# Will this change to a Trainium2 kernel pass its check?

The kernel runs 3 model parts in a row (persimmon, moonl, qwen317) on the 8 cores of one Trainium2 chip. It is written with Tile and Bass and kept as a source tree under src/, which a build step joins into one file. The check builds it, runs it in the instruction-level simulator with the race detector on, and compares the outputs with a reference. The source before the change passes.

## The change

~~~diff
--- a/src/common/consts.py
+++ b/src/common/consts.py
@@ -16,13 +16,21 @@
         self.eps = {eps: ctx.tile("eps", [P, 1], F32) for eps in (1e-5, 1e-6)}
     def first(self, ctx):
         nc = ctx.nc
-        nc.scalar.preload_act_table_set("natural_log_exp_and_others")
-        for eps, tile in self.eps.items():
-            nc.vector.memset(tile[:], eps)
+        rows = ctx.tile("vec_rows", [ROWS, P], BF)
+        self.at, n = {}, 0
+        for name, count in VECTORS:
+            small(ctx, rows[n : n + count, :], ctx.ins[name].rearrange("(k p) -> k p", p=P))
+            self.at[name] = n
+            n += count
         nc.gpsimd.memset(self.ident[:], 1.0)
         nc.gpsimd.affine_select(self.ident[:], self.ident[:], pattern=[[-1, P]], compare_op=ALU.is_equal,
                                 fill=0.0, base=0, channel_multiplier=1)
-        self._vectors(ctx)
+        for eps, tile in self.eps.items():
+            nc.vector.memset(tile[:], eps)
+        turned = ctx.mem.bank("vecT", [P, ROWS], BF, 7)
+        nc.tensor.transpose(turned[:], rows[:], self.ident[:ROWS, :ROWS])
+        nc.vector.tensor_copy(self.vec[:], turned[:])
+        nc.scalar.preload_act_table_set("natural_log_exp_and_others")
     def rest(self, ctx):
         nc = ctx.nc
         nc.vector.memset(self.ones[:], 1.0)
@@ -36,16 +44,6 @@
         nc.gpsimd.memset(self.pick_i[:], 0.0)
         for i in range(6):
             nc.gpsimd.tensor_copy(self.pick_i[:, i, OWN * i : OWN * i + OWN], self.pick[:])
-    def _vectors(self, ctx):
-        rows = ctx.tile("vec_rows", [ROWS, P], BF)
-        self.at, n = {}, 0
-        for name, count in VECTORS:
-            small(ctx, rows[n : n + count, :], ctx.ins[name].rearrange("(k p) -> k p", p=P))
-            self.at[name] = n
-            n += count
-        turned = ctx.mem.bank("vecT", [P, ROWS], BF, 7)
-        ctx.nc.tensor.transpose(turned[:], rows[:], self.ident[:ROWS, :ROWS])
-        ctx.nc.vector.tensor_copy(self.vec[:], turned[:])
     def col(self, name, k):
         n = self.at[name] + k
         return self.vec[:, n : n + 1]
--- a/src/common/exchange.py
+++ b/src/common/exchange.py
@@ -1,4 +1,6 @@
-from src.common.types import BF, GROUP, OWN
+from concourse import mybir
+from concourse.replica_groups import get_cc_xor_peer_info
+from src.common.types import BF, CORES, GROUP, OWN
 class Exchange:
     def __init__(self, ctx, outs, stream=None):
         self.ctx = ctx
@@ -24,9 +26,22 @@
     with Exchange(ctx, [out]) as ex:
         return ex.scatter(out, in_, pattern, **sizes)
 def publish(ctx, n, mine, tiles):
-    whole = ctx.nc.dram_tensor(f"whole_{n}", [tiles, 8, OWN, mine.shape[-1]], BF)
+    tc, nc = ctx.tc, ctx.nc
+    whole = nc.dram_tensor(f"whole_{n}", [tiles, CORES, OWN, mine.shape[-1]], BF)
     flat = whole[:, :, :, :].rearrange("i r j f -> (i r j) f")
-    with Exchange(ctx, [flat], stream="publish") as ex:
-        ex.gather(flat, mine, "R (i j) f -> S (i R j) f", j=OWN)
-    return ctx.nc.gpsimd.dma_start(out=ctx.outs[n][:, :], in_=flat)
+    with tc.collective(replica_groups=GROUP, shared_outs=[flat], sems=1, stream="publish") as cc:
+        (got,) = cc.sems
+        for arm in tc.SwitchCoreId([mybir.EngineType.Pool], n=128):
+            rank = arm.logical % CORES
+            own = whole[:, rank, :, :].rearrange("i j f -> (i j) f") if tiles == 1 else whole[:, rank, :, :]
+            if rank:
+                peer = get_cc_xor_peer_info(arm.logical, rank)
+                cc.remote_dma(own, mine, remote_sem=got, pid=peer.peer_pid, routing_id=peer.peer_routing_id,
+                              dma_engine_mask=peer.peer_dma_mask)
+            else:
+                total = sum(bin(get_cc_xor_peer_info(arm.logical + r, r).peer_dma_mask).count("1") for r in range(1, CORES))
+                cc.wait_entry_barrier(synchronizes=[flat])
+                nc.gpsimd.dma_start(out=own, in_=mine)
+                cc.wait_inc(got, total, acquire=[flat])
+                nc.gpsimd.dma_start(out=ctx.outs[n][:, :], in_=flat)
 
--- a/src/common/places.py
+++ b/src/common/places.py
@@ -20,7 +20,8 @@
     "w_up": (8, *(W + 88.5 + 8 * m for m in range(4))),
     "w_down": (8, W, W + 8, W + 16, W + 120.5),
     "h_all": (6, *(A + 6 * k for k in range(4))),
-    "x_ln": (4, A + 56.5), "n1": (4, A + 47), "h_own": (3, A + 51.5),
+    "x_ln": (4, A + 56.5), "n1": (4, A + 48), "h_own": (3, A + 52),
+    "h_in": (6, *(A + 24 + 6 * k for k in range(4))),
     "qkT": (6, A + 24), "v": (3, A + 30), "sq": (2, A + 33, A + 35), "qn": (2, A + 37, A + 39), "turned": (1, A + 41, A + 42),
     "tmp": (2, A + 43, A + 45), "p": (1.5, A + 47, A + 48.5, A + 50), "pT": (1.5, A + 51.5, A + 53, A + 54.5),
     "one": (1 / 32, *(A + 56 + i / 32 for i in range(16))), "mix_out": (3, A + 56.5), "mix_in": (3, A + 59.5),
@@ -32,18 +33,18 @@
 MOONL = {
     "m_w_q": (54, W + 24), "m_w_kv": (10.5, W + 78),
     "m_w_lift": (18, W + 88.5), "m_w_kT": (9, W + 106.5),
-    "m_w_o": (12, W, W + 12, W + 116),
+    "m_w_o": (12, W, W + 12, A + 39),
     "m_w_gu": (24, W + 24), "m_w_down": (12, W + 48),
-    "m_n1": (3, A + 39), "m_h": (2, A + 42), "m_lat_own": (1, A + 44), "m_lat": (5, A), "m_latT": (5, A + 5),
-    "m_qT": (2, A + 10), "m_rot": (1.5, A + 12), "m_t1": (3, A + 13.5), "m_t2": (3, A + 45), "m_rotT": (1, A + 48),
+    "m_n1": (3, W + 115.5), "m_h": (2, W + 118.5), "m_lat_own": (1, W + 120.5), "m_lat": (5, A), "m_latT": (5, A + 5),
+    "m_qT": (2, A + 10), "m_rot": (1.5, A + 12), "m_t1": (3, A + 13.5), "m_t2": (3, W + 121.5), "m_rotT": (1, W + 124.5),
     "m_qL": (5.75, A + 32), "m_p": (1.25, A + 56, A + 57.25, A + 58.5), "m_pT": (2, A + 18, A + 20), "m_mixL": (5.75, A + 24),
-    "m_mixT": (2, A + 30), "m_one": (1 / 32, *(A + 49 + i / 32 for i in range(16))), "m_sq": (1, A + 50),
+    "m_mixT": (2, A + 30), "m_one": (1 / 32, *(A + 55 + i / 32 for i in range(16))), "m_sq": (1, A + 38),
     "m_x3": (6, A + 32), "m_n3": (3, A + 39), "m_h3": (2, A + 42), "m_h3_all": (5, *(W + 88.5 + 5 * k for k in range(3))),
     "m_hid": (5, A + 44), "m_th": (1.25, A + 10, A + 11.25), "m_gate": (1.25, A + 12.5, A + 13.75),
     "m_part": (3, A + 55, A + 58), "m_arrived": (3, A, A + 3, A + 6, A + 16, A + 19), "m_y1": (3, W + 116),
 }
 QWEN = {
-    "k_past": (4, W + 106.5, W + 110.5), "v_past": (16, W),
+    "k_past": (4, W + 106.5, W + 110.5, W + 84, A + 10), "v_past": (16, W),
     "kT": (8, W + 16, A + 24), "q_w_qkv": (16, W + 60), "q_w_o": (8, W + 76),
     "q_y1": (3, W + 119), "q_x": (4, W + 24), "q_n": (4, W + 28), "q_part": (4, W + 32), "q_arrived": (4, W + 36), "q_y2": (4, W + 40),
     "q_sq": (2, W + 44), "q_h": (2, W + 46), "q_one": (0.125, W + 122), "q_u": (1, W + 122.25), "q_t": (1, W + 123.25),
--- a/src/common/stream.py
+++ b/src/common/stream.py
@@ -16,6 +16,6 @@
         for k in range(0, count, step or count):
             last = min(k + (step or count), count)
             self.load(tile[:, k:last, :], view[:, k:last, :])
-def small(ctx, out, in_):
-    return ctx.nc.gpsimd.dma_start(out=out, in_=in_)
+def small(ctx, out, in_, queue="scalar"):
+    return getattr(ctx.nc, queue).dma_start(out=out, in_=in_)
 
--- a/src/persimmon/attention.py
+++ b/src/persimmon/attention.py
@@ -5,7 +5,7 @@
 from src.persimmon import config as c
 from src.persimmon import heads, qkv
 from src.persimmon.ln1 import STEP
-BEHIND, AHEAD = 2, 2
+BEHIND, AHEAD = 2, 3
 def scores(ctx, plan, i, h, ring):
     nc, n = ctx.nc, 128 * (i + 1)
     pair, lo = h // 2, 64 * (h % 2)
@@ -45,7 +45,8 @@
             evac.copy(ctx, plan.v[:, project.i, :], project.v[:], on="act")
     turned = {}
     with ctx.tc.manual_schedule(engines={mybir.EngineType.PE}):
-        first = [qkv.Project(ctx, plan, i, *rings) for i, rings in enumerate(((ps_qk, ps_v), (Banks(ctx, "qk", [2]), Banks(ctx, "v", [3]))))]
+        more = [(Banks(ctx, "qk", [bank]), Banks(ctx, "v", [bank + 1])) for bank in (2, 4)]
+        first = [qkv.Project(ctx, plan, i, *rings) for i, rings in enumerate([(ps_qk, ps_v), *more])]
         for k in range(0, c.KT, STEP):
             for project in first:
                 for of_v in range(2):
--- a/src/persimmon/down.py
+++ b/src/persimmon/down.py
@@ -1,10 +1,12 @@
+from concourse import mybir
 from src.common import evac
 from src.common.arena import Banks
 from src.common.exchange import Exchange
 from src.common.types import ALU, BF, CORES, F32, OWN, P
 from src.persimmon import config as c
 CHUNKS = c.WIDTH // 512
-def chunk(ctx, plan, a, ring):
+MIDWAY = 3
+def chunk(ctx, plan, a, ring, midway):
     part = ctx.tile("part", [P, c.TILES, 512], BF)
     for i in range(c.TILES):
         y = ring.next([P, 512], F32)
@@ -12,6 +14,8 @@
             ctx.nc.tensor.matmul(y[:], plan.hid[:, k, i].rearrange("p r j -> p (r j)"), plan.w_down[a][:, k, :],
                                  start=k == 0, stop=k == c.HT - 1)
         evac.copy(ctx, part[:, i, :], y[:])
+        if i == MIDWAY:
+            midway()
     return part
 def collect(ctx, plan, a, ring):
     nc, n, cols = ctx.nc, c.MY_TOKENS, slice(512 * a, 512 * a + 512)
@@ -24,13 +28,13 @@
     plan.arrived = [ctx.tile("arrived", [P, c.TILES, 512], BF) for _ in range(CHUNKS)]
     plan.y = ctx.tile("y0", [c.MY_TOKENS, c.WIDTH], BF)
     ring, sums = Banks(ctx, "down", [0, 1, 2, 3]), Banks(ctx, "sum", [4, 5])
-    with Exchange(ctx, [t[:] for t in plan.arrived]) as ex:
+    def finish(a):
+        if a >= 0:
+            collect(ctx, plan, a, sums)
+            done(a)
+    with Exchange(ctx, [t[:] for t in plan.arrived]) as ex, ctx.tc.manual_schedule(engines={mybir.EngineType.PE}):
         for a in range(CHUNKS):
-            part = chunk(ctx, plan, a, ring)
+            part = chunk(ctx, plan, a, ring, lambda: finish(a - 1))
             ex.scatter(plan.arrived[a][:], part[:], "R (S j) i f -> S (R j) i f", j=OWN)
-            if a:
-                collect(ctx, plan, a - 1, sums)
-                done(a - 1)
-        collect(ctx, plan, CHUNKS - 1, sums)
-        done(CHUNKS - 1)
+    return lambda: finish(CHUNKS - 1)
 
--- a/src/persimmon/heads.py
+++ b/src/persimmon/heads.py
@@ -39,6 +39,6 @@
         nc.gpsimd.tensor_tensor(o4[:, a, :, 32:64], q4[:, a, :, 32:64], wide(plan.table, 32, 64)[:, a], ALU.mult)
         nc.vector.tensor_tensor(t[:, a, :, 0:16], q4[:, a, :, 16:32], wide(plan.swing, 0, 16)[:, a], ALU.mult)
         nc.vector.tensor_tensor(t[:, a, :, 16:32], q4[:, a, :, 0:16], wide(plan.swing, 16, 32)[:, a], ALU.mult)
-        nc.vector.tensor_tensor(o4[:, a, :, 0:32], u[:, a], t[:, a], ALU.add)
+        nc.gpsimd.tensor_tensor(o4[:, a, :, 0:32], u[:, a], t[:, a], ALU.add)
     return out
 
--- a/src/persimmon/ln1.py
+++ b/src/persimmon/ln1.py
@@ -14,7 +14,13 @@
     own, ring = ctx.tile("h_own", [P, c.KT, n], BF), Banks(ctx, "turn1", [6, 7])
     turn.with_gain(ctx, ring, rows, lambda k: own[:, k, :], "persimmon_g_a", "persimmon_b_a", step=STEP)
     plan.h = [ctx.tile("h_all", [P, STEP, CORES, n], BF) for _ in range(c.KT // STEP)]
-    with Exchange(ctx, [h[:] for h in plan.h]) as ex:
-        for k, h in enumerate(plan.h):
-            plan.h_arrived = ex.gather(h[:], own[:, STEP * k : STEP * k + STEP, :], "R p k t -> S p k R t")
+    arrived = [ctx.tile("h_in", [P, CORES, STEP * n], BF) for _ in plan.h]
+    with Exchange(ctx, [h[:] for h in arrived]) as ex:
+        for k, h in enumerate(arrived):
+            plan.h_arrived = ex.gather(h[:], own[:, STEP * k : STEP * k + STEP, :].rearrange("p k t -> p (k t)"))
+    for h, got in zip(plan.h, arrived):
+        by_feature = got[:].rearrange("p r (k t) -> p k r t", t=n)
+        for a in range(STEP):
+            engine = (nc.vector, nc.vector, nc.scalar, nc.gpsimd)[a]
+            (engine.copy if engine is nc.scalar else engine.tensor_copy)(h[:, a], by_feature[:, a])
 
--- a/src/persimmon/ln2.py
+++ b/src/persimmon/ln2.py
@@ -1,7 +1,7 @@
 from src.common import evac, norms, turn
 from src.common.arena import Banks
 from src.common.exchange import Exchange
-from src.common.types import ALU, BF, CORES, F32, P
+from src.common.types import ACT, ALU, BF, CORES, F32, P
 from src.persimmon import config as c
 STEP = 4
 def norm(ctx, plan):
@@ -11,9 +11,13 @@
     norms.moments(ctx, [y[:] for y in plan.x1_ps], n, per, mv)
     norms.inverse_root(ctx, st[:n, 26:27], mv[:, 1:2], c.EPS)
     rows, plan.x1 = ctx.tile("n2", [n, c.WIDTH], BF), ctx.tile("x1", [n, c.WIDTH], F32)
+    nc.vector.tensor_scalar(st[:n, 27:28], mv[:, 0:1], st[:n, 26:27], -1.0, ALU.mult, ALU.mult)
     for k, y in enumerate(plan.x1_ps):
         cols = slice(512 * k, 512 * k + 512)
-        nc.vector.tensor_scalar(rows[:, cols], y[:], mv[:, 0:1], st[:n, 26:27], ALU.subtract, ALU.mult)
+        if k % 2:
+            nc.scalar.activation(rows[:, cols], y[:], ACT.Identity, bias=st[:n, 27:28], scale=st[:n, 26:27])
+        else:
+            nc.vector.tensor_scalar(rows[:, cols], y[:], mv[:, 0:1], st[:n, 26:27], ALU.subtract, ALU.mult)
     for k, y in enumerate(plan.x1_ps):
         nc.scalar.copy(plan.x1[:, 512 * k : 512 * k + 512], y[:])
     return rows
--- a/src/qwen317/loads.py
+++ b/src/qwen317/loads.py
@@ -45,9 +45,9 @@
     raw = ctx.tile("q_raw", [c.ROWS, 4, c.HEAD], BF)
     for n, name in enumerate(("cos", "sin")):
         for half in range(2):
-            small(ctx, raw[:, n, 64 * half : 64 * half + 64], ctx.ins[f"qwen317_{name}"].broadcast_to([c.ROWS, 64]))
+            small(ctx, raw[:, n, 64 * half : 64 * half + 64], ctx.ins[f"qwen317_{name}"].broadcast_to([c.ROWS, 64]), "gpsimd")
     for n, name in enumerate(("g_qn", "g_kn")):
-        small(ctx, raw[:, 2 + n, :], ctx.ins[f"qwen317_{name}"].unsqueeze(0).broadcast_to([c.ROWS, c.HEAD]))
+        small(ctx, raw[:, 2 + n, :], ctx.ins[f"qwen317_{name}"].unsqueeze(0).broadcast_to([c.ROWS, c.HEAD]), "gpsimd")
     for n, factor in enumerate((c.SCALE, 1.0)):
         nc.vector.scalar_tensor_tensor(plan.table[:, n, 0, :], raw[:, 0, :], factor, raw[:, 2 + n, :], ALU.mult, ALU.mult)
         for half in range(2):
--- a/src/schedule.py
+++ b/src/schedule.py
@@ -39,21 +39,22 @@
     up.run(ctx, plan)
     m_loads.lift(ctx, after)
     m_loads.turn_lift(ctx, after)
-    down.run(ctx, plan, lambda a: moonl_begins(ctx, plan, after, a))
+    return down.run(ctx, plan, lambda a: moonl_begins(ctx, plan, after, a))
 def moonl_begins(ctx, before, plan, a):
     plan.y0 = before.y
     if a < latent.CHUNKS:
         latent.squares(ctx, plan, a)
     if a == latent.CHUNKS - 1:
         latent.norm(ctx, plan)
-def moonl(ctx, plan, after):
+def moonl(ctx, plan, after, finish_before):
     m_loads.o(ctx, plan)
     latent.project(ctx, plan)
     query.run(ctx, plan)
+    finish_before()
     ctx.stream.hold(plan.lat_arrived)
+    keys = [q_loads.keys(ctx, quarter) for quarter in range(4)]
     m_loads.mlp(ctx, plan)
     q_loads.weights(ctx, after)
-    keys = [q_loads.keys(ctx, quarter) for quarter in range(2)]
     latent.turn_all(ctx, plan)
     m_attention.run(ctx, plan)
     m_attention.lift(ctx, plan)
@@ -61,8 +62,6 @@
     ring = Banks(ctx, "kT", [2, 3])
     for quarter in range(4):
         q_loads.turn_keys(ctx, after, quarter, keys[quarter], ring)
-        if quarter < 2:
-            keys.append(q_loads.keys(ctx, quarter + 2))
     ctx.stream.hold(plan.hg_arrived)
     q_loads.values(ctx, after)
     q_loads.tables(ctx, after)
@@ -80,7 +79,7 @@
     out.run(ctx, plan)
 def run(ctx):
     first, second, third = Persimmon(), Moonl(), Qwen()
-    persimmon(ctx, first, second)
-    sums = moonl(ctx, second, third)
+    finish = persimmon(ctx, first, second)
+    sums = moonl(ctx, second, third, finish)
     qwen(ctx, second, third, sums)
 
~~~

## Review

The diff moves many tiles in src/common/places.py, among them m_n1, m_h, m_lat_own, m_t2, m_rotT, m_w_o, m_sq, k_past and the new h_in. Which offsets and sizes do the tables give before the change, and which other tiles lie at the new offsets?

~~~text
$ cat -n src/common/places.py | sed -n '1,75p'
1	SBUF_KB = 207.5
2	W, A = 16.5, 145.0
3	def _const(byte, size):
4	    return (size / 1024, byte / 1024)
5	CONST = {
6	    "ident": _const(0, 256), "mask": _const(256, 256), "ones": _const(512, 256), "pick": _const(768, 32),
7	    "vec": _const(800, 480), "eps": (32 / 1024, 1280 / 1024, 1312 / 1024), "own16": _const(1344, 32), "own": _const(1376, 192),
8	    "source": _const(1568, 64), "vec_rows": _const(1632, 256), "pick_i": _const(2848, 1152),
9	    "stats": (160 / 1024, *((1888 + 160 * i) / 1024 for i in range(6))),
10	    "rows": _const(4000, 4096),
11	    "x_own": _const(8096, 4096),
12	    "q_raw": _const(8096, 1024),
13	    "table": _const(12192, 3072), "swing": _const(15264, 1536),
14	    "m_turn_k": _const(12192, 512), "m_turn_q": _const(12704, 512), "m_cs": _const(13216, 256),
15	    "q_table": _const(13472, 2048), "of_batch": _const(15520, 1024),
16	}
17	PERSIMMON = {
18	    "w_qkv": (24, W),
19	    "w_o": (16, *(W + 24 + 16 * a for a in range(4))),
20	    "w_up": (8, *(W + 88.5 + 8 * m for m in range(4))),
21	    "w_down": (8, W, W + 8, W + 16, W + 120.5),
22	    "h_all": (6, *(A + 6 * k for k in range(4))),
23	    "x_ln": (4, A + 56.5), "n1": (4, A + 47), "h_own": (3, A + 51.5),
24	    "qkT": (6, A + 24), "v": (3, A + 30), "sq": (2, A + 33, A + 35), "qn": (2, A + 37, A + 39), "turned": (1, A + 41, A + 42),
25	    "tmp": (2, A + 43, A + 45), "p": (1.5, A + 47, A + 48.5, A + 50), "pT": (1.5, A + 51.5, A + 53, A + 54.5),
26	    "one": (1 / 32, *(A + 56 + i / 32 for i in range(16))), "mix_out": (3, A + 56.5), "mix_in": (3, A + 59.5),
27	    "cs": (0.5, A + 33), "gains": (0.5, A + 35),
28	    "x1": (8, A + 24), "n2": (4, A + 32), "h2": (3, A + 36), "h2_all": (6, *(A + 6 * k for k in range(4))),
29	    "hid": (12, A + 39), "relu": (1.5, A + 51, A + 52.5, A + 54), "y0": (4, A + 51),
30	    "part": (6, A + 56, A + 32), "arrived": (6, *(A + 6 * a for a in range(4))),
31	}
32	MOONL = {
33	    "m_w_q": (54, W + 24), "m_w_kv": (10.5, W + 78),
34	    "m_w_lift": (18, W + 88.5), "m_w_kT": (9, W + 106.5),
35	    "m_w_o": (12, W, W + 12, W + 116),
36	    "m_w_gu": (24, W + 24), "m_w_down": (12, W + 48),
37	    "m_n1": (3, A + 39), "m_h": (2, A + 42), "m_lat_own": (1, A + 44), "m_lat": (5, A), "m_latT": (5, A + 5),
38	    "m_qT": (2, A + 10), "m_rot": (1.5, A + 12), "m_t1": (3, A + 13.5), "m_t2": (3, A + 45), "m_rotT": (1, A + 48),
39	    "m_qL": (5.75, A + 32), "m_p": (1.25, A + 56, A + 57.25, A + 58.5), "m_pT": (2, A + 18, A + 20), "m_mixL": (5.75, A + 24),
40	    "m_mixT": (2, A + 30), "m_one": (1 / 32, *(A + 49 + i / 32 for i in range(16))), "m_sq": (1, A + 50),
41	    "m_x3": (6, A + 32), "m_n3": (3, A + 39), "m_h3": (2, A + 42), "m_h3_all": (5, *(W + 88.5 + 5 * k for k in range(3))),
42	    "m_hid": (5, A + 44), "m_th": (1.25, A + 10, A + 11.25), "m_gate": (1.25, A + 12.5, A + 13.75),
43	    "m_part": (3, A + 55, A + 58), "m_arrived": (3, A, A + 3, A + 6, A + 16, A + 19), "m_y1": (3, W + 116),
44	}
45	QWEN = {
46	    "k_past": (4, W + 106.5, W + 110.5), "v_past": (16, W),
47	    "kT": (8, W + 16, A + 24), "q_w_qkv": (16, W + 60), "q_w_o": (8, W + 76),
48	    "q_y1": (3, W + 119), "q_x": (4, W + 24), "q_n": (4, W + 28), "q_part": (4, W + 32), "q_arrived": (4, W + 36), "q_y2": (4, W + 40),
49	    "q_sq": (2, W + 44), "q_h": (2, W + 46), "q_one": (0.125, W + 122), "q_u": (1, W + 122.25), "q_t": (1, W + 123.25),
50	    "q_qkv": (0.75, W + 124.25), "q_qm": (1, W + 125), "q_p": (1, W + 126), "q_pT": (0.25, W + 127), "q_fresh": (0.0625, W + 127.25),
51	    "q_mix": (0.0625, W + 127.5),
52	}
53	PLACES = CONST | PERSIMMON | MOONL | QWEN
~~~

The tables show the offsets: the third m_w_o moves from W + 116 onto A + 39, where hid lies, and m_lat_own at W + 120.5 falls in the fourth w_down. The diff also defers finish(3) of src/persimmon/down.py past latent.project. What do latent.squares, norm and project in src/moonl/latent.py need, and what is CHUNKS?

~~~text
$ cat -n src/moonl/latent.py | sed -n '1,75p'
1	from src.common import evac, exchange, norms, rotary, turn
2	from src.common.arena import Banks
3	from src.common.types import ACT, AX, BF, F32, OWN, P
4	from src.moonl import config as c
5	CHUNKS = c.WIDTH // 512
6	def squares(ctx, plan, a):
7	    n = c.MY_TOKENS
8	    if a == 0:
9	        plan.one = ctx.tile("m_one", [P, 8], F32)
10	    sq = ctx.tile("m_sq", [n, 512], BF)
11	    ctx.nc.scalar.activation(sq[:], plan.y0[:n, 512 * a : 512 * a + 512], ACT.Square, accum_out=plan.one[:n, a : a + 1])
12	def norm(ctx, plan):
13	    nc, n, one = ctx.nc, c.MY_TOKENS, plan.one
14	    nc.vector.reduce_sum(one[:n, 3:4], one[:n, 0:CHUNKS], axis=AX.X)
15	    norms.inverse_root(ctx, one[:n, 4:5], one[:n, 3:4], c.EPS, 1.0 / c.WIDTH)
16	    rows = ctx.tile("m_n1", [n, c.WIDTH], BF)
17	    nc.vector.tensor_scalar_mul(rows[:], plan.y0[:n, : c.WIDTH], one[:n, 4:5])
18	    plan.h = ctx.tile("m_h", [P, c.KT, n], BF)
19	    turn.with_gain(ctx, Banks(ctx, "m_turn", [6, 7]), rows, lambda k: plan.h[:, k, :], "moonl_g_a")
20	def project(ctx, plan):
21	    nc, n, one = ctx.nc, c.MY_TOKENS, ctx.tile("m_one", [P, 8], F32)
22	    ps = Banks(ctx, "m_kv", [0]).next([n, c.LAT + c.ROT], F32)
23	    for k in range(c.KT):
24	        nc.tensor.matmul(ps[:], plan.h[:, k, :], plan.w_kv[:, k, :], start=k == 0, stop=k == c.KT - 1)
25	    sq = ctx.tile("m_sq", [n, 512], BF)
26	    nc.scalar.activation(sq[:, : c.LAT], ps[:, : c.LAT], ACT.Square, accum_out=one[:n, 0:1])
27	    norms.inverse_root(ctx, one[:n, 1:2], one[:n, 0:1], c.EPS, 1.0 / c.LAT)
28	    own = ctx.tile("m_lat_own", [n, 512], BF)
29	    plan.t1, plan.t2 = ctx.tile("m_t1", [n, c.HEADS, c.ROT], F32), ctx.tile("m_t2", [n, c.HEADS, c.ROT], F32)
30	    rotary.turn(ctx, [own[:, lo : lo + 64].unsqueeze(1) for lo in (384, 448)], ps[:, c.LAT :].unsqueeze(1), plan.turn_k,
31	                plan.t1[:, 0:1, :], plan.t2[:, 0:1, :])
32	    nc.vector.tensor_scalar_mul(own[:, : c.LAT], ps[:, : c.LAT], one[:n, 1:2])
33	    plan.lat = ctx.tile("m_lat", [P, c.TILES, 512], BF)
34	    plan.lat_arrived = exchange.gather(ctx, plan.lat[:], own[:], "R (i j) f -> S (R j) i f", j=OWN)
35	def turn_all(ctx, plan):
36	    plan.latT, ring = ctx.tile("m_latT", [P, c.LT + 1, c.TOKENS], BF), Banks(ctx, "m_latT", [6, 7])
37	    for k in range(c.LT + 1):
38	        ps = ring.next([P, c.TOKENS], BF)
39	        for i in range(c.TILES):
40	            ctx.nc.tensor.transpose(ps[:, 128 * i : 128 * i + 128], plan.lat[:, i, 128 * k : 128 * k + 128], ctx.const.ident[:])
41	        evac.copy(ctx, plan.latT[:, k, :], ps[:], ctx.const.col("moonl_g_c", k) if k < c.LT else None)
~~~

The placement tables give fixed offsets but no rule for sharing them. Where do the tile and bank mechanisms of the arena lie, and what offset and tag do they give a new tile?

~~~text
$ grep -rnE '.*' src/common/arena.py
1:from contextlib import ExitStack
2:from src.common.places import PLACES, SBUF_KB
3:KB = 1024
4:BANK = 2 * KB
5:SIZE = {"bfloat16": 2, "float32": 4}
6:class Arena:
7:    def __init__(self, tc):
8:        self.stack, self.count, self.turns = ExitStack(), 0, {}
9:        self.sb = self.stack.enter_context(tc.sbuf_pool(name="arena", bufs=1))
10:        self.ps = self.stack.enter_context(tc.psum_pool(name="banks", bufs=1))
11:    def _tag(self, name):
12:        self.count += 1
13:        return f"{name}_{self.count}"
14:    def tile(self, name, shape, dtype):
15:        size, *slots = PLACES[name]
16:        turn = self.turns[name] = self.turns.get(name, -1) + 1
17:        offset, need = int(slots[turn % len(slots)] * KB), SIZE[dtype.name]
18:        for n in shape[1:]:
19:            need *= n
20:        assert need <= size * KB and offset + need <= SBUF_KB * KB and offset % 32 == 0, (name, need, size, offset)
21:        return self.sb.tile(shape, dtype, name=name, tag=self._tag(name), offset=offset)
22:    def bank(self, name, shape, dtype, bank):
23:        return self.ps.tile(shape, dtype, name=name, tag=self._tag(name), offset=bank * BANK)
24:    def close(self):
25:        self.stack.close()
26:class Banks:
27:    def __init__(self, ctx, name, banks):
28:        self.mem, self.name, self.banks, self.turn = ctx.mem, name, list(banks), 0
29:    def next(self, shape, dtype):
30:        bank = self.banks[self.turn % len(self.banks)]
31:        self.turn += 1
32:        return self.mem.bank(self.name, shape, dtype, bank)
~~~

CHUNKS in src/moonl/latent.py is the width over 512, not yet known, and the arena gives every tile a fixed offset with a fresh tag. From the publish hunk: how did Exchange in src/common/exchange.py set semaphores and counts before the change?

~~~text
$ cat -n src/common/exchange.py | sed -n '1,40p'
1	from src.common.types import BF, GROUP, OWN
2	class Exchange:
3	    def __init__(self, ctx, outs, stream=None):
4	        self.ctx = ctx
5	        self.block = ctx.tc.collective(replica_groups=GROUP, shared_outs=outs, sems=len(outs), stream=stream)
6	    def __enter__(self):
7	        self.handle, self.sent = self.block.__enter__(), 0
8	        return self
9	    def __exit__(self, *error):
10	        return self.block.__exit__(*error)
11	    def _send(self, out, in_, **pattern):
12	        cc, sem = self.handle, self.handle.sems[self.sent]
13	        self.sent += 1
14	        inc = cc.remote_dma_broadcast_einops(out, in_, remote_sem=sem, **pattern)
15	        return cc.wait_inc(sem, inc, acquire=[out])
16	    def gather(self, out, in_, pattern="R p f -> S p R f", **sizes):
17	        return self._send(out, in_, repeat=pattern, sizes=sizes or None)
18	    def scatter(self, out, in_, pattern="R p S f -> S p R f", **sizes):
19	        return self._send(out, in_, rearrange=pattern, sizes=sizes or None)
20	def gather(ctx, out, in_, pattern="R p f -> S p R f", **sizes):
21	    with Exchange(ctx, [out]) as ex:
22	        return ex.gather(out, in_, pattern, **sizes)
23	def scatter(ctx, out, in_, pattern="R p S f -> S p R f", **sizes):
24	    with Exchange(ctx, [out]) as ex:
25	        return ex.scatter(out, in_, pattern, **sizes)
26	def publish(ctx, n, mine, tiles):
27	    whole = ctx.nc.dram_tensor(f"whole_{n}", [tiles, 8, OWN, mine.shape[-1]], BF)
28	    flat = whole[:, :, :, :].rearrange("i r j f -> (i r j) f")
29	    with Exchange(ctx, [flat], stream="publish") as ex:
30	        ex.gather(flat, mine, "R (i j) f -> S (i R j) f", j=OWN)
31	    return ctx.nc.gpsimd.dma_start(out=ctx.outs[n][:, :], in_=flat)
~~~

The arena lines do not show how a collective counts arrivals; the new publish hunk calls the collective directly. Which library files define the remote DMA, the entry barrier and the wait on increments?

~~~text
$ grep -rnE 'def (collective|remote_dma|wait_entry_barrier|wait_inc|all_to_all|gather|_emit_entry|get_cc_xor_peer_info|SwitchCoreId)|entry_barrier|class .*Collective' lib/concourse
(library or docs, not printed)
~~~

The arena does not say when loads and holds are issued. From the schedule hunks, which postpone finish(3), move the keys loads and drop later ones: what is the whole order of tiles and loads in src/schedule.py before the change?

~~~text
$ cat -n src/schedule.py | sed -n '1,80p'
1	from src.common import exchange
2	from src.common.arena import Banks
3	from src.moonl import attention as m_attention
4	from src.moonl import config as m
5	from src.moonl import down as m_down
6	from src.moonl import latent
7	from src.moonl import loads as m_loads
8	from src.moonl import oproj as m_oproj
9	from src.moonl import query
10	from src.moonl import up as m_up
11	from src.moonl.plan import Plan as Moonl
12	from src.persimmon import attention, down, heads, ln1, ln2, loads, oproj, up
13	from src.persimmon import config as p
14	from src.persimmon.plan import Plan as Persimmon
15	from src.qwen317 import attention as q_attention
16	from src.qwen317 import heads as q_heads
17	from src.qwen317 import loads as q_loads
18	from src.qwen317 import out, take
19	from src.qwen317.plan import Plan as Qwen
20	def persimmon(ctx, plan, after):
21	    loads.ln_rows(ctx, plan)
22	    loads.qkv(ctx, plan)
23	    ctx.const.first(ctx)
24	    loads.biases(ctx, plan)
25	    ln1.run(ctx, plan)
26	    ctx.const.rest(ctx)
27	    heads.tables(ctx, plan)
28	    ctx.stream.hold(plan.h_arrived)
29	    loads.o(ctx, plan)
30	    loads.up(ctx, plan)
31	    loads.own_rows(ctx, plan)
32	    attention.run(ctx, plan)
33	    loads.down(ctx, plan)
34	    m_loads.tables(ctx, after, plan.pid)
35	    oproj.run(ctx, plan)
36	    ln2.run(ctx, plan)
37	    ctx.stream.hold(plan.hg_arrived)
38	    m_loads.q(ctx, after)
39	    up.run(ctx, plan)
40	    m_loads.lift(ctx, after)
41	    m_loads.turn_lift(ctx, after)
42	    down.run(ctx, plan, lambda a: moonl_begins(ctx, plan, after, a))
43	def moonl_begins(ctx, before, plan, a):
44	    plan.y0 = before.y
45	    if a < latent.CHUNKS:
46	        latent.squares(ctx, plan, a)
47	    if a == latent.CHUNKS - 1:
48	        latent.norm(ctx, plan)
49	def moonl(ctx, plan, after):
50	    m_loads.o(ctx, plan)
51	    latent.project(ctx, plan)
52	    query.run(ctx, plan)
53	    ctx.stream.hold(plan.lat_arrived)
54	    m_loads.mlp(ctx, plan)
55	    q_loads.weights(ctx, after)
56	    keys = [q_loads.keys(ctx, quarter) for quarter in range(2)]
57	    latent.turn_all(ctx, plan)
58	    m_attention.run(ctx, plan)
59	    m_attention.lift(ctx, plan)
60	    m_oproj.run(ctx, plan)
61	    ring = Banks(ctx, "kT", [2, 3])
62	    for quarter in range(4):
63	        q_loads.turn_keys(ctx, after, quarter, keys[quarter], ring)
64	        if quarter < 2:
65	            keys.append(q_loads.keys(ctx, quarter + 2))
66	    ctx.stream.hold(plan.hg_arrived)
67	    q_loads.values(ctx, after)
68	    q_loads.tables(ctx, after)
69	    m_up.run(ctx, plan)
70	    exchange.publish(ctx, 0, plan.y0[:], p.TILES)
71	    return m_down.run(ctx, plan)
72	def qwen(ctx, before, plan, sums):
73	    chunks = take.take(ctx, plan, before.y)
74	    m_down.collect(ctx, before, m_down.ORDER[1:], sums)
75	    take.norm(ctx, plan, chunks)
76	    ps = q_heads.project(ctx, plan)
77	    q_heads.norm_and_turn(ctx, plan, ps)
78	    exchange.publish(ctx, 1, before.y[:], m.TILES)
79	    q_attention.run(ctx, plan)
80	    out.run(ctx, plan)
~~~

Src/schedule.py runs project and query.run where the change leaves finish(3) open. The latent code writes m_sq, m_n1 and m_h in squares and norm, and m_lat_own and m_t2 in project; Exchange used a broadcast with a returned count. Library definitions of remote DMA lie at lib/concourse/tile.py 727 to 1214. How does src/moonl/loads.py fill m_w_lift, m_w_kT and m_w_o?

~~~text
$ cat -n src/moonl/loads.py | sed -n '1,60p'
1	import concourse.bass as bass
2	from src.common import evac
3	from src.common.arena import Banks
4	from src.common.types import BF, F32, OWN, P
5	from src.moonl import config as c
6	def q(ctx, plan):
7	    plan.w_kv = ctx.tile("m_w_kv", [P, c.KT, c.LAT + c.ROT], BF)
8	    plan.w_q = ctx.tile("m_w_q", [P, c.KT, c.HEADS, c.HEAD_Q], BF)
9	    ctx.stream.rows(plan.w_kv, ctx.ins["moonl_w_kv"])
10	    ctx.stream.rows(plan.w_q.rearrange("p k h e -> p k (h e)"), ctx.ins["moonl_w_q"], 4)
11	def lift(ctx, plan):
12	    plan.w_lift = ctx.tile("m_w_lift", [P, c.LT, c.HEADS, 256], BF)
13	    ctx.stream.rows(plan.w_lift.rearrange("p k h e -> p k (h e)"), ctx.ins["moonl_w_lift"])
14	def o(ctx, plan):
15	    plan.w_o = []
16	    for a in range(c.WIDTH // 512):
17	        tile = ctx.tile("m_w_o", [P, c.KT, 512], BF)
18	        ctx.stream.rows(tile, ctx.ins["moonl_w_o"][:, 512 * a : 512 * a + 512])
19	        plan.w_o.append(tile)
20	def mlp(ctx, plan):
21	    plan.w_gu = ctx.tile("m_w_gu", [P, c.KT, 2, c.MY_HIDDEN], BF)
22	    plan.w_down = ctx.tile("m_w_down", [P, c.HT, c.WIDTH], BF)
23	    for n, name in enumerate(("gate", "up")):
24	        ctx.stream.load(plan.w_gu[:, :, n, :], ctx.ins[f"moonl_w_{name}"].rearrange("(k p) c -> p k c", p=P))
25	    ctx.stream.rows(plan.w_down, ctx.ins["moonl_w_down"])
26	def tables(ctx, plan, pid):
27	    nc, n = ctx.nc, c.MY_TOKENS
28	    plan.turn_k, plan.turn_q = ctx.tile("m_turn_k", [n, 2, c.ROT], F32), ctx.tile("m_turn_q", [n, 2, c.ROT], F32)
29	    cs, own16 = ctx.tile("m_cs", [n, 2, 32], BF), ctx.tile("own16", [P, OWN], BF)
30	    plan.own = ctx.tile("own", [P, c.PAIRS, OWN], BF)
31	    for i in range(c.TILES):
32	        for k, name in enumerate(("cos", "sin")):
33	            ctx.stream.load(cs[OWN * i : OWN * i + OWN, k, :], ctx.ins[f"moonl_{name}"][bass.ds(pid * OWN + 128 * i, OWN), :])
34	    ctx.stream.load(own16[:], ctx.const.ident[:, bass.ds(pid * OWN, OWN)])
35	    nc.vector.tensor_copy(plan.own[:], own16[:].unsqueeze(1).broadcast_to([P, c.PAIRS, OWN]))
36	    for table, factor in ((plan.turn_k, 1.0), (plan.turn_q, c.SCALE)):
37	        for half in range(2):
38	            lo = 32 * half
39	            nc.vector.tensor_scalar_mul(table[:, 0, lo : lo + 32], cs[:, 0, :], factor)
40	            nc.vector.tensor_scalar_mul(table[:, 1, lo : lo + 32], cs[:, 1, :], factor * (2 * half - 1))
41	def turn_lift(ctx, plan):
42	    plan.w_kT, ring = ctx.tile("m_w_kT", [P, c.HEADS, c.LAT], BF), Banks(ctx, "m_kT", [6, 7])
43	    for h in range(0, c.HEADS, 2):
44	        ps = ring.next([P, 2, c.LAT], BF)
45	        for a in range(2):
46	            for k in range(c.LT):
47	                ctx.nc.tensor.transpose(ps[:, a, 128 * k : 128 * k + 128], plan.w_lift[:, k, h + a, 0:128], ctx.const.ident[:])
48	        evac.copy(ctx, plan.w_kT[:, h : h + 2, :], ps[:])
~~~

The loads lines show that m_w_o, m_w_kv, m_w_lift and m_w_kT are whole tiles and that o fills three chunks when the width allows. From the changed table: where does every tile get allocated in MoonL, above all m_qT, m_rot and m_t1, whose bytes the fourth k_past at A + 10 will take?

~~~text
$ grep -rnE 'ctx\.tile\(|Banks\(|w_kT|plan\.t[12]|manual_schedule|WIDTH =|plan\.qT|plan\.one' src/moonl
src/moonl/latent.py:9:        plan.one = ctx.tile("m_one", [P, 8], F32)
src/moonl/latent.py:10:    sq = ctx.tile("m_sq", [n, 512], BF)
src/moonl/latent.py:11:    ctx.nc.scalar.activation(sq[:], plan.y0[:n, 512 * a : 512 * a + 512], ACT.Square, accum_out=plan.one[:n, a : a + 1])
src/moonl/latent.py:13:    nc, n, one = ctx.nc, c.MY_TOKENS, plan.one
src/moonl/latent.py:16:    rows = ctx.tile("m_n1", [n, c.WIDTH], BF)
src/moonl/latent.py:18:    plan.h = ctx.tile("m_h", [P, c.KT, n], BF)
src/moonl/latent.py:19:    turn.with_gain(ctx, Banks(ctx, "m_turn", [6, 7]), rows, lambda k: plan.h[:, k, :], "moonl_g_a")
src/moonl/latent.py:21:    nc, n, one = ctx.nc, c.MY_TOKENS, ctx.tile("m_one", [P, 8], F32)
src/moonl/latent.py:22:    ps = Banks(ctx, "m_kv", [0]).next([n, c.LAT + c.ROT], F32)
src/moonl/latent.py:25:    sq = ctx.tile("m_sq", [n, 512], BF)
src/moonl/latent.py:28:    own = ctx.tile("m_lat_own", [n, 512], BF)
src/moonl/latent.py:29:    plan.t1, plan.t2 = ctx.tile("m_t1", [n, c.HEADS, c.ROT], F32), ctx.tile("m_t2", [n, c.HEADS, c.ROT], F32)
src/moonl/latent.py:31:                plan.t1[:, 0:1, :], plan.t2[:, 0:1, :])
src/moonl/latent.py:33:    plan.lat = ctx.tile("m_lat", [P, c.TILES, 512], BF)
src/moonl/latent.py:36:    plan.latT, ring = ctx.tile("m_latT", [P, c.LT + 1, c.TOKENS], BF), Banks(ctx, "m_latT", [6, 7])
src/moonl/down.py:8:    part = ctx.tile("m_part", [P, c.WIDTH], BF)
src/moonl/down.py:26:    plan.arrived = [ctx.tile("m_arrived", [P, c.WIDTH], BF) for _ in range(c.TILES)]
src/moonl/down.py:27:    plan.y = ctx.tile("m_y1", [c.MY_TOKENS, c.WIDTH], BF)
src/moonl/down.py:28:    ring, sums = Banks(ctx, "m_down", [0, 1, 2, 3]), Banks(ctx, "m_sum", [4, 5, 6])
src/moonl/query.py:7:    plan.qT, ring = ctx.tile("m_qT", [P, c.HEADS, n], BF), Banks(ctx, "m_q", [4, 5])
src/moonl/query.py:13:        evac.copy(ctx, plan.qT[:, lo : lo + 6, :], ps[:])
src/moonl/query.py:16:    rot, ring = ctx.tile("m_rot", [n, c.HEADS, c.ROT], BF), Banks(ctx, "m_rot", [1, 2])
src/moonl/query.py:21:        rotary.turn(ctx, [rot[:, lo:hi, :]], ps[:], plan.turn_q, plan.t1[:, lo:hi, :], plan.t2[:, lo:hi, :])
src/moonl/query.py:25:    plan.rotT = ctx.tile("m_rotT", [P, c.TILES, c.PAIRS, 16], BF)
src/moonl/query.py:26:    ps = Banks(ctx, "m_rotT", [3]).next([P, c.PAIRS, n], BF)
src/moonl/query.py:32:    plan.qL, ring = ctx.tile("m_qL", [P, c.LT, c.TILES, 2, c.PAIRS, 16], BF), Banks(ctx, "m_qL", [0, 1, 2, 4, 5])
src/moonl/query.py:38:                nc.tensor.matmul(ps[:, a, :], plan.w_kT[:, h, 128 * k : 128 * k + 128], plan.qT[:, h, :], start=True, stop=True)
src/moonl/up.py:7:    th, g = ctx.tile("m_th", [P, 4, n], F32), ctx.tile("m_gate", [P, 4, n], F32)
src/moonl/up.py:16:    plan.hid, ring = ctx.tile("m_hid", [P, c.HT, c.TILES, CORES, OWN], BF), Banks(ctx, "m_gu", [2, 3, 4, 5, 6, 7])
src/moonl/attention.py:32:    plan.mixL = ctx.tile("m_mixL", [P, c.LT, 2, c.PAIRS, c.MY_TOKENS], BF)
src/moonl/attention.py:33:    one_bank, two_banks = Banks(ctx, "m_s", [0, 1, 2, 3]), Banks(ctx, "m_s2", [0, 2])
src/moonl/attention.py:34:    ps_t, ps_m, waiting, pTs = Banks(ctx, "m_pT", [4, 5]), Banks(ctx, "m_mix", [6, 7]), [], {}
src/moonl/attention.py:38:            pTs[i] = ctx.tile("m_pT", [P, c.TILES, 2, c.ROWS], BF)
src/moonl/attention.py:42:    with ctx.tc.manual_schedule(engines={mybir.EngineType.PE}):
src/moonl/attention.py:47:                p, one = ctx.tile("m_p", [c.ROWS, c.TOKENS], BF), ctx.tile("m_one", [P, 8], F32)
src/moonl/attention.py:56:    plan.mixT, ring = ctx.tile("m_mixT", [P, c.HEADS, n], BF), Banks(ctx, "m_lift", [0, 2])
src/moonl/loads.py:7:    plan.w_kv = ctx.tile("m_w_kv", [P, c.KT, c.LAT + c.ROT], BF)
src/moonl/loads.py:8:    plan.w_q = ctx.tile("m_w_q", [P, c.KT, c.HEADS, c.HEAD_Q], BF)
src/moonl/loads.py:12:    plan.w_lift = ctx.tile("m_w_lift", [P, c.LT, c.HEADS, 256], BF)
src/moonl/loads.py:17:        tile = ctx.tile("m_w_o", [P, c.KT, 512], BF)
(54 lines in all)
~~~

The loads lines left open the PE order under AHEAD = 3. From the attention hunk: which banks do the rings, the scores and the three first projections hold, and what is the manual PE order?

~~~text
$ cat -n src/persimmon/attention.py | sed -n '1,80p'
1	from concourse import mybir
2	from src.common import evac, softmax, turn
3	from src.common.arena import Banks
4	from src.common.types import BF, CORES, F32, P
5	from src.persimmon import config as c
6	from src.persimmon import heads, qkv
7	from src.persimmon.ln1 import STEP
8	BEHIND, AHEAD = 2, 2
9	def scores(ctx, plan, i, h, ring):
10	    nc, n = ctx.nc, 128 * (i + 1)
11	    pair, lo = h // 2, 64 * (h % 2)
12	    q = plan.qkT[lo : lo + 64, pair, 128 * i : 128 * i + 128]
13	    s = ring.next([P, max(n, 512)], F32)
14	    for a in range(0, n, 512):
15	        b = min(a + 512, n)
16	        nc.tensor.matmul(s[:, a:b], q, plan.qkT[lo : lo + 64, c.PAIRS + pair, a:b], start=True, stop=b < n)
17	    nc.tensor.matmul(s[:, n - 128 : n], ctx.const.ident[:], ctx.const.mask[:], start=False, stop=True)
18	    return s
19	def mix(ctx, plan, i, h, p, ps_t, out):
20	    nc, lo = ctx.nc, 64 * (h % 2)
21	    ps, pT = ps_t.next([P, c.TILES, P], BF), ctx.tile("pT", [P, c.TILES, P], BF)
22	    turn.blocks(ctx, ps, p, 0, i + 1)
23	    evac.copy(ctx, pT[:, : i + 1, :], ps[:, : i + 1, :], on="act")
24	    for k in range(i + 1):
25	        nc.tensor.matmul(out[lo : lo + 64, :], plan.v[:, k, 64 * h : 64 * h + 64], pT[:, k, :], start=k == 0, stop=k == i)
26	def run(ctx, plan):
27	    nc = ctx.nc
28	    plan.qkT = ctx.tile("qkT", [P, 2 * c.PAIRS, c.TOKENS], BF)
29	    plan.v = ctx.tile("v", [P, c.TILES, c.MY_COLS], BF)
30	    plan.send = ctx.tile("mix_out", [P, CORES, c.PAIRS, c.TILES, 16], BF)
31	    ps_qk, ps_v, ps_t, ps_m = (Banks(ctx, name, [bank]) for name, bank in (("qk", 0), ("v", 1), ("turn", 6), ("mix", 7)))
32	    one_bank, two_banks = Banks(ctx, "s", [2, 3, 4, 5]), Banks(ctx, "s2", [2, 4])
33	    waiting = []
34	    def finish():
35	        i, h, p = waiting.pop(0)
36	        if h % 2 == 0:
37	            plan.out = ps_m.next([P, P], F32)
38	        mix(ctx, plan, i, h, p, ps_t, plan.out)
39	        if h % 2:
40	            evac.copy(ctx, plan.send[:, :, h // 2, i, :], plan.out[:].rearrange("p (s j) -> p s j", j=16), on="dve")
41	    def after_quarter(project, n):
42	        if n == 1:
43	            turned[project.i] = heads.norm_and_turn(ctx, plan, project.i, project.qk)
44	        if n == 3:
45	            evac.copy(ctx, plan.v[:, project.i, :], project.v[:], on="act")
46	    turned = {}
47	    with ctx.tc.manual_schedule(engines={mybir.EngineType.PE}):
48	        first = [qkv.Project(ctx, plan, i, *rings) for i, rings in enumerate(((ps_qk, ps_v), (Banks(ctx, "qk", [2]), Banks(ctx, "v", [3]))))]
49	        for k in range(0, c.KT, STEP):
50	            for project in first:
51	                for of_v in range(2):
52	                    project.piece(of_v, k, STEP)
53	        for project in first:
54	            for n in (1, 3):
55	                after_quarter(project, n)
56	        for i in range(c.TILES):
57	            qkv.transpose(ctx, plan, i, turned[i], ps_t)
58	            project = qkv.Project(ctx, plan, i + AHEAD, ps_qk, ps_v) if i + AHEAD < c.TILES else None
59	            for h in range(c.MY_HEADS):
60	                n = 128 * (i + 1)
61	                s = scores(ctx, plan, i, h, one_bank if n <= 512 else two_banks)
62	                p, one = ctx.tile("p", [P, c.TOKENS], BF), ctx.tile("one", [P, 4], F32)
63	                softmax.rows(ctx, p[:, :n], s[:, :n], one, nc.vector)
64	                waiting.append((i, h, p))
65	                if project:
66	                    project.quarter(h)
67	                    after_quarter(project, h)
68	                if len(waiting) > BEHIND:
69	                    finish()
70	        while waiting:
71	            finish()
~~~

The earlier grep pointed to lib/concourse/tile.py 727 to 1214 for the collective calls. From the publish hunk, which calls remote_dma inside arms for single ranks: which barrier and semaphore rules do remote_dma and wait_entry_barrier keep?

~~~text
$ cat -n lib/concourse/tile.py | sed -n '1106,1185p'
(library or docs, not printed)
~~~

The attention lines show the banks, and with AHEAD = 3, three norm_and_turn results stand before transpose(0) at line 57. The MoonL grep shows qT, rot and rotT allocated in query.py; whether qT is read after query.run was not shown. The tile.py lines show remote_dma passing on whatever _entry_barrier_wait_once returns (line 1136). Which tile does heads.norm_and_turn return as turned[i], against two slots for turned in places.py line 24?

~~~text
$ cat -n src/persimmon/heads.py | sed -n '1,44p'
1	from src.common import norms
2	from src.common.stream import small
3	from src.common.types import ACT, ALU, AX, BF, F32, P
4	from src.persimmon import config as c
5	def tables(ctx, plan):
6	    nc = ctx.nc
7	    plan.table = ctx.tile("table", [P, c.TILES, 2, c.HEAD], F32)
8	    plan.swing = ctx.tile("swing", [P, c.TILES, 2, 2 * c.ROT], F32)
9	    cs, gains = ctx.tile("cs", [P, c.TILES, 2, c.ROT], BF), ctx.tile("gains", [P, 2, c.HEAD], BF)
10	    for n, name in enumerate(("cos", "sin")):
11	        small(ctx, cs[:, :, n, :], ctx.ins[f"persimmon_{name}"].rearrange("(i p) d -> p i d", p=P))
12	    for n, name in enumerate(("g_qn", "g_kn")):
13	        small(ctx, gains[:, n, :], ctx.ins[f"persimmon_{name}"].unsqueeze(0).broadcast_to([P, c.HEAD]))
14	    for n, factor in enumerate((c.SCALE, 1.0)):
15	        g = lambda a, b: gains[:, n, a:b].unsqueeze(1).broadcast_to([P, c.TILES, b - a])
16	        full, swing = plan.table[:, :, n, :], plan.swing[:, :, n, :]
17	        for half in range(2):
18	            lo, hi = 16 * half, 16 * half + 16
19	            nc.vector.scalar_tensor_tensor(full[:, :, lo:hi], cs[:, :, 0, :], factor, g(lo, hi), ALU.mult, ALU.mult)
20	            other = 16 - lo
21	            nc.vector.scalar_tensor_tensor(swing[:, :, lo:hi], cs[:, :, 1, :], factor * (2 * half - 1), g(other, other + 16),
22	                                           ALU.mult, ALU.mult)
23	        nc.vector.tensor_scalar_mul(full[:, :, 32:], g(32, 64), factor)
24	def norm_and_turn(ctx, plan, i, qk):
25	    nc = ctx.nc
26	    sq, qn, one = ctx.tile("sq", [P, 512], F32), ctx.tile("qn", [P, 512], F32), ctx.tile("stats", [P, 40], F32)
27	    tmp, out = ctx.tile("tmp", [P, 2, 256], F32), ctx.tile("turned", [P, 512], BF)
28	    by_head = lambda t: t.rearrange("p (h d) -> p h d", d=c.HEAD)
29	    nc.scalar.activation(sq[:], qk[:], ACT.Square)
30	    nc.vector.reduce_sum(one[:, 0:8], by_head(sq[:]), axis=AX.X)
31	    norms.inverse_root(ctx, one[:, 8:16], one[:, 0:8], c.EPS, 1.0 / c.HEAD)
32	    nc.vector.tensor_tensor(by_head(qn[:]), by_head(qk[:]), one[:, 8:16].unsqueeze(2).broadcast_to([P, 8, c.HEAD]), ALU.mult)
33	    split = lambda t: t.rearrange("p (a h d) -> p a h d", a=2, d=c.HEAD)
34	    q4, o4 = split(qn[:]), split(out[:])
35	    wide = lambda t, a, b: t[:, i, :, a:b].unsqueeze(2).broadcast_to([P, 2, 4, b - a])
36	    u, t = (tmp[:, k, :].rearrange("p (a h d) -> p a h d", a=2, d=32) for k in range(2))
37	    for a in range(2):
38	        nc.gpsimd.tensor_tensor(u[:, a], q4[:, a, :, 0:32], wide(plan.table, 0, 32)[:, a], ALU.mult)
39	        nc.gpsimd.tensor_tensor(o4[:, a, :, 32:64], q4[:, a, :, 32:64], wide(plan.table, 32, 64)[:, a], ALU.mult)
40	        nc.vector.tensor_tensor(t[:, a, :, 0:16], q4[:, a, :, 16:32], wide(plan.swing, 0, 16)[:, a], ALU.mult)
41	        nc.vector.tensor_tensor(t[:, a, :, 16:32], q4[:, a, :, 0:16], wide(plan.swing, 16, 32)[:, a], ALU.mult)
42	        nc.vector.tensor_tensor(o4[:, a, :, 0:32], u[:, a], t[:, a], ALU.add)
43	    return out
~~~

The heads lines show that norm_and_turn returns turned (line 27), with two slots in places.py line 24; the third call comes before the read of turned[0] at attention.py line 57. How do the docs say a tile is released once a later tile takes its bytes?

~~~text
$ grep -rnE '([Rr]elease|overlap|deadlock|stale|reuse).*(tile|slot|buf|offset|alloc)|(tile|slot).*([Rr]elease|overlap|deadlock|stale)' docs
(library or docs, not printed)
~~~

The docs grep pointed to docs/trainium-docs/programming-models/02-tile.md lines 48 and 246: tiles placed by offset may overlap, Tile holds back the first write to a tile until older tiles sharing bytes with it have been used for the last time, and a release depends on all accessors. Whether qT has readers after query.run stayed unshown, and so did the clean-up of the publish semaphore. Does the changed kernel pass with the moved tiles, AHEAD = 3 and the rank-0 publish?

## Verdict

1. The change moves tiles, defers collect(3) past query.run, raises AHEAD to 3, adds h_in and sends publish to rank 0.
2. MoonL bytes: m_w_o[2] moves to A+39..A+51, over hid. Of the tiles allocated in latent.py and query.py, these move away: m_n1 W+115.5..118.5, m_h 118.5..120.5, m_lat_own to 121.5, m_t2 to 124.5, m_rotT to 125.5; m_sq goes to A+38..39, the m_one slots to A+55..55.5. So loads.o takes no bytes of m_h, which project reads later (latent.py 24). m_n1 starts where m_w_kT ends, 106.5+9. This point is closed by places.py.
3. Deferred finish(3): arrived[3] holds A+18..24; m_lat, m_qT, m_rot and m_t1 end at A+16.5, m_qL starts at A+32. y0 keeps A+51..55. MoonL normalises at its last chunk, likely a=2. This point is likely closed.
4. k_past at W+84 follows m_w_kv, at A+10 follows m_qT; whether m_qT has later readers was not read. This point stays open but is light.
5. AHEAD = 3: turned has two slots, and the third result comes before transpose(0). The release depends on all accessors, so its write likely waits for transpose(0), which needs the first result and no later one. This weighs most; likely a wait without a cycle.
6. Publish: remote_dma passes on the result of _entry_barrier_wait_once (tile.py 1136). Its count, and outputs written on rank 0 alone, stay open; likely sound.
7. Outcome: passes, likely.

Forecast: passes.

## The check

~~~text
tile_stack_persimmon_moonl_qwen317.py: 42 modules, 1285 lines
Relative error of output 0 in the simulator: 3.797e-03
Relative error of output 1 in the simulator: 5.227e-03
Relative error of output 2 in the simulator: 5.074e-03
1 passed
~~~

## What the pass rests on

The check passed, so the waits left open did not close into a cycle. The moved m_w_o in places.py is the other half of moving m_h and m_lat_own to W + 118.5 and W + 120.5. Does the kernel still build if the third m_w_o returns to W + 116, across m_n1, m_h, m_lat_own, m_t2 and m_rotT?

The third m_w_o at A + 39 keeps it clear of W + 115.5 to W + 125.5, where m_n1, m_h, m_lat_own, m_t2 and m_rotT now lie. At W + 116 with 12 KB it covers m_lat_own, which project writes after loads.o allocated m_w_o. That write must wait for the release of m_w_o, thus for its readers in the output projection; these need attention, which needs m_lat, gathered from m_lat_own. The waits close a cycle, so the build should end in a deadlock.

~~~diff
--- a/src/common/places.py
+++ b/src/common/places.py
@@ -33,7 +33,7 @@
 MOONL = {
     "m_w_q": (54, W + 24), "m_w_kv": (10.5, W + 78),
     "m_w_lift": (18, W + 88.5), "m_w_kT": (9, W + 106.5),
-    "m_w_o": (12, W, W + 12, A + 39),
+    "m_w_o": (12, W, W + 12, W + 116),
     "m_w_gu": (24, W + 24), "m_w_down": (12, W + 48),
     "m_n1": (3, W + 115.5), "m_h": (2, W + 118.5), "m_lat_own": (1, W + 120.5), "m_lat": (5, A), "m_latT": (5, A + 5),
     "m_qT": (2, A + 10), "m_rot": (1.5, A + 12), "m_t1": (3, A + 13.5), "m_t2": (3, W + 121.5), "m_rotT": (1, W + 124.5),
~~~

Likely a deadlock at the build: Tile's scheduler should report a wait for tile slots or releases around m_w_o and m_lat_own or m_t2, and the 8 cores should never run.

~~~text
tile_stack_persimmon_moonl_qwen317.py: 42 modules, 1285 lines
E   concourse.bass_interp.DeadlockException: Deadlock detected!
E   Tile m_qL_2346 (needed by I-2347, InstMatmult from src/moonl/query.py:38) is waiting for a slot of tag 'm_qL_358' of pool 'banks' (bufs=1); live tiles on the bytes of that tag's free slots: m_kv_2121.
E   Tile m_qL_2354 (needed by I-2355, InstMatmult from src/moonl/query.py:38) is waiting for a slot of tag 'm_qL_359' of pool 'banks' (bufs=1); live tiles on the bytes of that tag's free slots: m_rot_2153.
E   Tile m_qL_2362 (needed by I-2363, InstMatmult from src/moonl/query.py:38) is waiting for a slot of tag 'm_qL_360' of pool 'banks' (bufs=1); live tiles on the bytes of that tag's free slots: m_rot_2170.
E   Tile m_t2_2140 (needed by I-2142, InstTensorTensor from src/common/rotary.py:7) is waiting for a slot of tag 'm_t2_347' of pool 'arena' (bufs=1); live tiles on the bytes of that tag's free slots: m_w_o_2118.
E   If tiles on the same bytes must be live at the same time, give one of them other bytes, for example with offset= or a larger ring window.
Core 0 deadlocked waiting for tile slot m_qL_2346 (space=PSUM, bytes=262144, tag=Some("m_qL_358_banks_98")) in I-2347
Core 0 deadlocked waiting for tile slot m_qL_2354 (space=PSUM, bytes=262144, tag=Some("m_qL_359_banks_98")) in I-2355
Core 0 deadlocked waiting for tile slot m_qL_2362 (space=PSUM, bytes=262144, tag=Some("m_qL_360_banks_98")) in I-2363
Core 0 deadlocked waiting for tile slot m_t2_2140 (space=SB, bytes=393216, tag=Some("m_t2_347_arena_95")) in I-2142
Core 0 deadlocked waiting for tile slot m_t2_2140 (space=SB, bytes=393216, tag=Some("m_t2_347_arena_95")) in I-2184
(cores stuck: [0]; every core's waits and its program are in check.log)
1 failed
~~~

## Why

In src/common/places.py the third m_w_o leaves W + 116 for A + 39, while m_n1, m_h, m_lat_own, m_t2 and m_rotT move into W + 115.5 to W + 125.5. With both moves the kernel passed. With m_w_o alone put back, Tile's scheduler deadlocked: m_t2, needed in src/common/rotary.py:7, waited for bytes on which m_w_o was live. That turn precedes the gather of m_lat in latent.project; m_oproj.run comes later in src/schedule.py. The messages do not name the pending readers of m_w_o, and no run isolates AHEAD = 3, the deferred finish(3) or the publish. In these sources, the build held where the third m_w_o shared no bytes with m_t2, which latent.project allocates after m_loads.o has allocated m_w_o, and deadlocked where it lay across m_t2 and its neighbours.

Read before the verdict: src/common/places.py:1-75, src/moonl/latent.py:1-75, src/common/exchange.py:1-40, src/schedule.py:1-80, src/moonl/loads.py:1-60, src/persimmon/attention.py:1-80, lib/concourse/tile.py:1106-1185, src/persimmon/heads.py:1-44.
